# Will this change to a Trainium2 kernel pass its check?

The kernel runs 3 model parts in a row (dcn, ernie, nllbd) on the 8 cores of one Trainium2 chip. It is written with Tile and Bass and kept as a source tree under src/, which a build step joins into one file. The check builds it, runs it in the instruction-level simulator with the race detector on, and compares the outputs with a reference. The source before the change passes.

## The change

~~~diff
--- a/src/common/exchange.py
+++ b/src/common/exchange.py
@@ -51,7 +51,7 @@
             self._send_deferred()
             assert name in self.arrival or not self.kit.long_done, f"{name} is never sent"
             if name not in self.arrival:
-                yield 0.0, 1.0
+                yield 0.0, 1.0, 0.0
         yield from self.kit.clock.until(self.arrival[name], share)
     def swap_pairs(self, name: str, pieces: list) -> None:
         out, sem = self.landings[name], self.sem[name]
--- a/src/common/kit.py
+++ b/src/common/kit.py
@@ -19,6 +19,7 @@
         self.rank = self.tc.nc.sync.partition_id()
         self.parity = self.rank % 2
         self.parity_dve = self.tc.nc.vector.partition_id() % 2
+        self.fill = None
         self.net = None
         self.vec = None
     def enter(self, stage: str) -> None:
--- a/src/common/mm.py
+++ b/src/common/mm.py
@@ -33,9 +33,9 @@
     tokens = ps.shape[0]
     pairs = [(ones[:1, :tokens], row) for row in rows] + [(lhsT(k), weight(k)) for k in range(k_tiles)]
     return accumulate(nc, ps, pairs)
-def scale_rows(kit, weight, k_tiles: int, gain: str) -> None:
+def scale_rows(kit, weight, k_tiles: int, gain: str, multiply) -> None:
     for k in range(k_tiles):
-        kit.nc.scalar.mul(out=weight[:, k, :], in_=weight[:, k, :], mul=kit.vec.col(gain, k))
+        multiply(weight[:, k, :], weight[:, k, :], kit.vec.col(gain, k))
 def warm(kit, microseconds: float) -> None:
     some, n = kit.sb("warm"), 256
     count = int(microseconds / busy(1, n))
--- a/src/common/weave.py
+++ b/src/common/weave.py
@@ -4,20 +4,32 @@
     def until(self, when: float, share: float = 0.0):
         yield 0.0, max(0.0, when - self.now), share
 REST = 2.5
-def weave(clock: Clock, long, fill, warm, at_end) -> None:
+LEAST = 1.8
+class Fill:
+    def __init__(self, clock: Clock, chain):
+        self.clock, self.chain, self.light, self.ready = clock, chain, False, 0.0
+    def spend(self, budget: float, end: float, only_light: bool) -> None:
+        while budget > 0.0 and self.ready < max(end, self.clock.now + 0.1) and not (only_light and not self.light):
+            self.clock.now = max(self.clock.now, self.ready)
+            unit = next(self.chain, None)
+            if unit is None:
+                return
+            busy, gap, *network = unit
+            if network:
+                self.ready = self.clock.now + gap
+            else:
+                budget -= busy + gap
+                self.clock.now += busy + gap
+def weave(clock: Clock, long, fill: Fill, warm, at_end) -> None:
     for busy, gap, *share in long:
         clock.now += busy
-        end, left = clock.now + gap, share[0] if share else 0.0
-        while left > 0.0:
-            unit = next(fill, None)
-            if unit is None:
-                break
-            left -= unit[0] + unit[1]
-            clock.now += unit[0] + unit[1]
+        end = clock.now + gap
+        if share:
+            fill.spend(share[0], end, False)
+        elif gap >= LEAST:
+            fill.spend(gap, end, True)
         warm(end - clock.now - REST)
         clock.now = max(clock.now, end)
     at_end()
-    for busy, gap, *_ in fill:
-        clock.now += busy + gap
-        warm(gap - REST)
+    fill.spend(1e9, 1e9, False)
 
--- a/src/ernie/attention.py
+++ b/src/ernie/attention.py
@@ -45,10 +45,10 @@
     for j, first in [*units, (None, None)]:
         if j is not None:
             probs = probabilities(j, first)
-            yield busy(group * (j + 2), P), 1.8 if c.fills else 0.4
+            yield busy(group * (j + 2), P), 1.0 if c.fills else 0.4
         if before:
             turned(*before)
-            yield busy(group * (before[0] + 1), P), 0.6 if c.fills else 0.2
+            yield busy(group * (before[0] + 1), P), 0.4 if c.fills else 0.2
         if to_mix is not None:
             mixed(to_mix)
             yield busy(to_mix + 1, 2 * P), 0.0
--- a/src/schedule.py
+++ b/src/schedule.py
@@ -3,7 +3,7 @@
 from src.common.kit import Kit
 from src.common.mm import scale_rows, warm
 from src.common.vectors import Vectors
-from src.common.weave import weave
+from src.common.weave import Fill, weave
 from src.dcn import cross, deep, tail
 from src.dcn import enter as dcn_enter
 from src.ernie import attention, mlp, oproj, qkv, rope
@@ -23,7 +23,8 @@
         landings |= {name: outputs.landing(kit, name, blocks) for name, blocks in OUTPUTS.items()}
         with exchange.opened(kit, landings) as kit.net:
             dcn(kit)
-            weave(kit.clock, long_chain(kit), filling_chain(kit), lambda us: warm(kit, us), kit.end_long)
+            kit.fill = Fill(kit.clock, filling_chain(kit))
+            weave(kit.clock, long_chain(kit), kit.fill, lambda us: warm(kit, us), kit.end_long)
             print("CLOCK", [(n, round(t, 1)) for n, t in kit.log], "end", round(kit.clock.now, 1))
         kit.enter("end")
 def dcn(kit) -> None:
@@ -58,7 +59,7 @@
     yield from stage("ernie.norm", ernie_enter.run(kit, kit.ring(0, 4)))
     kit.vec.turn("ernie.cols", kit.ring(6, 1))
     for name in ("wk", "wq", "wv"):
-        scale_rows(kit, kit.sb(f"ernie.{name}"), 8, "ernie_g_a")
+        scale_rows(kit, kit.sb(f"ernie.{name}"), 8, "ernie_g_a", kit.nc.scalar.mul)
     rope.tables(kit, kit.ring(2, 2))
     kit.vec.turn("nllbd.turned", kit.ring(7, 1))
     yield 2.0, 0.0
@@ -67,19 +68,19 @@
     yield from stage("ernie.qkv.a", qkv.run(kit, kit.ring(4, 4), A))
     yield from stage("ernie.attn.a", attention.attend(kit, A, kit.ring(4, 2), kit.ring(6, 1), kit.ring(7, 1)))
     y0.send(1)
-    yield from landed("ernie.mix.in.a", 9.0)
+    yield from landed("ernie.mix.in.a", 9.5)
     kit.net.window(8.0)
     yield from stage("ernie.o.a", oproj.run(kit, high, A))
     y0.send(2)
     for name in ("wg", "wu"):
-        scale_rows(kit, kit.sb(f"ernie.{name}"), 8, "ernie_g_m")
+        scale_rows(kit, kit.sb(f"ernie.{name}"), 8, "ernie_g_m", kit.nc.vector.tensor_scalar_mul)
     kit.vec.cast("nllbd.direct")
-    yield from landed("ernie.h2T.all.a", 9.0)
+    yield from landed("ernie.h2T.all.a", 9.5)
     kit.net.window(12.0)
     yield from stage("ernie.up.a", mlp.up(kit, high, A))
     yield from stage("ernie.down.a", mlp.down(kit, high, A))
     y0.own()
-    yield from landed("ernie.part.in.a", 12.0)
+    yield from landed("ernie.part.in.a", 16.0)
     yield from stage("ernie.out.a", ernie_leave.run(kit, high, A))
     yield from stage("nllbd.in", nllbd_enter.run(kit))
     y0.send(2)
@@ -90,7 +91,7 @@
     yield from stage("nllbd.qkv", narrow.qkv(kit, high))
     yield from stage("nllbd.attn", attend.own(kit, high))
     y0.send(2)
-    yield from landed("nllbd.mix.own", 7.0)
+    yield from landed("nllbd.mix.own", 6.0)
     kit.net.window(18.0)
     yield from stage("nllbd.o", residual.run(kit, high, "o", kit.sb("nllbd.in")))
     yield from stage("nllbd.cq", narrow.norm(kit, high, kit.sb("nllbd.x"), "c"))
@@ -98,7 +99,7 @@
     yield from stage("nllbd.cattn", attend.cross(kit, high))
     y0.send(1)
     y1.send(1)
-    yield from landed("nllbd.mix.cross", 5.0)
+    yield from landed("nllbd.mix.cross", 4.0)
     kit.net.window(14.0)
     yield from stage("nllbd.co", residual.run(kit, high, "co", kit.sb("nllbd.x")))
     yield from stage("nllbd.up", narrow.norm(kit, high, kit.sb("nllbd.x"), "m"))
@@ -106,26 +107,29 @@
     y0.finish()
     y1.own()
     y1.finish()
-    yield from landed("nllbd.hid.all", 9.0)
+    yield from landed("nllbd.hid.all", 6.0)
     kit.net.window(99.0)
     yield from stage("nllbd.down", nllbd_mlp.down(kit, high))
     yield from stage("nllbd.out", nllbd_leave.send(kit))
-    yield from landed("nllbd.last.all", 8.0)
+    yield from landed("nllbd.last.all", 6.0)
     nllbd_leave.finish(kit)
 def filling_chain(kit):
     low, most, landed = kit.ring(0, 4), kit.ring(0, 5), kit.net.landed
-    def stage(name: str, chain):
+    def stage(name: str, chain, light: bool = False):
+        kit.fill.light = light
+        yield 0.0, 0.0
         kit.enter(name)
         yield from chain
     yield from landed("ernie.hT.all.b")
     yield from stage("ernie.qkv.b", qkv.run(kit, low, B))
     yield from stage("ernie.attn.b", attention.attend(kit, B, kit.ring(0, 4), kit.ring(4, 1), kit.ring(5, 1)))
-    yield from stage("nllbd.mem", memory.run(kit, low))
+    yield from stage("nllbd.mem", memory.run(kit, low), light=True)
     yield from landed("ernie.mix.in.b")
     yield from stage("ernie.o.b", oproj.run(kit, most, B))
+    kit.fill.light = True
     yield from landed("ernie.h2T.all.b")
-    yield from stage("ernie.up.b", mlp.up(kit, most, B))
-    yield from stage("ernie.down.b", mlp.down(kit, most, B))
+    yield from stage("ernie.up.b", mlp.up(kit, most, B), light=True)
+    yield from stage("ernie.down.b", mlp.down(kit, most, B), light=True)
     yield from landed("ernie.part.in.b")
     yield from stage("ernie.out.b", ernie_leave.run(kit, most, B))
     kit.enter("end.fill")
~~~

## Review

The change reworks the weave of the long and filling chains, moves one weight scaling to the vector engine and alters time shares. What does src/schedule.py state about the order of stages, the rings used and the sends?

~~~text
$ cat -n src/schedule.py | sed -n '1,80p'
1	from src import plan
2	from src.common import consts, exchange, outputs
3	from src.common.kit import Kit
4	from src.common.mm import scale_rows, warm
5	from src.common.vectors import Vectors
6	from src.common.weave import weave
7	from src.dcn import cross, deep, tail
8	from src.dcn import enter as dcn_enter
9	from src.ernie import attention, mlp, oproj, qkv, rope
10	from src.ernie import enter as ernie_enter
11	from src.ernie import leave as ernie_leave
12	from src.ernie.config import A, B
13	from src.nllbd import attend, memory, narrow, residual
14	from src.nllbd import enter as nllbd_enter
15	from src.nllbd import leave as nllbd_leave
16	from src.nllbd import mlp as nllbd_mlp
17	OUTPUTS = {"out0": 8, "out1.a": A.count} | {f"out1.b{j}": 1 for j in range(B.count)}
18	def run(tc, ins, outs) -> None:
19	    with tc.sbuf_pool(name="sbuf", bufs=1) as sbuf, tc.psum_pool(name="psum", bufs=1) as psum, tc.manual_schedule():
20	        kit = Kit(tc, ins, outs, sbuf, psum, plan.STAGES, plan.slots(), plan.loads())
21	        kit.vec = Vectors(kit, plan.GROUPS)
22	        landings = {name: kit.sb(name)[:] for name in plan.LANDINGS}
23	        landings |= {name: outputs.landing(kit, name, blocks) for name, blocks in OUTPUTS.items()}
24	        with exchange.opened(kit, landings) as kit.net:
25	            dcn(kit)
26	            weave(kit.clock, long_chain(kit), filling_chain(kit), lambda us: warm(kit, us), kit.end_long)
27	            print("CLOCK", [(n, round(t, 1)) for n, t in kit.log], "end", round(kit.clock.now, 1))
28	        kit.enter("end")
29	def dcn(kit) -> None:
30	    consts.make(kit)
31	    dcn_enter.load(kit)
32	    kit.enter("dcn.in")
33	    warm(kit, 5.0)
34	    dcn_enter.turned(kit, kit.ring(1, 4))
35	    warm(kit, 1.0)
36	    kit.vec.turn("dcn.cols", kit.ring(1, 1))
37	    kit.enter("dcn.c0")
38	    cross.run(kit, 0, kit.ring(0, 2))
39	    kit.enter("dcn.d1")
40	    deep.first(kit, kit.ring(2, 4))
41	    kit.enter("dcn.c1")
42	    cross.run(kit, 1, kit.ring(0, 2))
43	    kit.enter("dcn.d2")
44	    deep.second(kit, kit.ring(2, 2))
45	    kit.enter("dcn.d3")
46	    sums = deep.last(kit, kit.ring(4, 4))
47	    kit.enter("dcn.c2")
48	    tail.cross(kit, kit.ring(0, 4))
49	    tail.norm(kit)
50	    tail.finish(kit, sums)
51	def long_chain(kit):
52	    high, landed = kit.ring(6, 2), kit.net.landed
53	    y0 = outputs.Output(kit, "out0", 0, 0, OUTPUTS["out0"], kit.sb("dcn.y")[:])
54	    y1 = outputs.Output(kit, "out1.a", 1, A.cols.start, A.count, kit.sb("ernie.y.a")[:])
55	    def stage(name: str, chain):
56	        kit.enter(name)
57	        yield from chain
58	    yield from stage("ernie.norm", ernie_enter.run(kit, kit.ring(0, 4)))
59	    kit.vec.turn("ernie.cols", kit.ring(6, 1))
60	    for name in ("wk", "wq", "wv"):
61	        scale_rows(kit, kit.sb(f"ernie.{name}"), 8, "ernie_g_a")
62	    rope.tables(kit, kit.ring(2, 2))
63	    kit.vec.turn("nllbd.turned", kit.ring(7, 1))
64	    yield 2.0, 0.0
65	    yield from landed("ernie.hT.all.a")
66	    kit.net.window(12.0)
67	    yield from stage("ernie.qkv.a", qkv.run(kit, kit.ring(4, 4), A))
68	    yield from stage("ernie.attn.a", attention.attend(kit, A, kit.ring(4, 2), kit.ring(6, 1), kit.ring(7, 1)))
69	    y0.send(1)
70	    yield from landed("ernie.mix.in.a", 9.0)
71	    kit.net.window(8.0)
72	    yield from stage("ernie.o.a", oproj.run(kit, high, A))
73	    y0.send(2)
74	    for name in ("wg", "wu"):
75	        scale_rows(kit, kit.sb(f"ernie.{name}"), 8, "ernie_g_m")
76	    kit.vec.cast("nllbd.direct")
77	    yield from landed("ernie.h2T.all.a", 9.0)
78	    kit.net.window(12.0)
79	    yield from stage("ernie.up.a", mlp.up(kit, high, A))
80	    yield from stage("ernie.down.a", mlp.down(kit, high, A))
~~~

The first lines of src/schedule.py showed the long chain up to ernie.down.a. How does src/common/kit.py define enter, ring, sb and the clock, and what do stages do to slots and loads?

~~~text
$ cat -n src/common/kit.py | sed -n '1,80p'
1	from src.common.arena import Arena
2	from src.common.stream import Stream
3	from src.common.weave import Clock
4	SBUF_LIMIT = 207 * 1024
5	def whole(tensor):
6	    return tensor[tuple(slice(None) for _ in tensor.shape)]
7	class Kit:
8	    def __init__(self, tc, ins, outs, sbuf, psum, stages, slots, loads):
9	        self.tc, self.nc = tc, tc.nc
10	        self.ins = {name: whole(t) for name, t in ins.items()}
11	        self.outs = [whole(t) for t in outs]
12	        self.stages = {s.name for s in stages}
13	        self.entered: set[str] = set()
14	        self.clock, self.long_done = Clock(), False
15	        self.arena = Arena(sbuf, psum, slots, stages, SBUF_LIMIT)
16	        self.stream = Stream(self, loads)
17	        self.sb, self.ring = self.arena.sb, self.arena.ring
18	        self.log: list[tuple[str, float]] = []
19	        self.rank = self.tc.nc.sync.partition_id()
20	        self.parity = self.rank % 2
21	        self.parity_dve = self.tc.nc.vector.partition_id() % 2
22	        self.net = None
23	        self.vec = None
24	    def enter(self, stage: str) -> None:
25	        assert stage in self.stages, stage
26	        self.entered.add(stage)
27	        self.log.append((stage, self.clock.now))
28	        self.stream.pump()
29	    def end_long(self) -> None:
30	        self.long_done = True
31	    def born(self, slot: str) -> bool:
32	        return self.arena.slots[slot].born in self.entered
33	    def event(self, name: str, inst=None) -> None:
34	        self.stream.event(name, inst)
~~~

The first lines of src/schedule.py showed that landings and waits pass through kit.net. How does src/common/exchange.py order sends, semaphores, windows and landed, and where does it yield?

~~~text
$ cat -n src/common/exchange.py | sed -n '1,80p'
1	from contextlib import contextmanager
2	from concourse import mybir
3	from concourse.libnrt import get_dma_mask_from_physical
4	from concourse.replica_groups import PhysicalAddress, logical_to_physical_core_id
5	from src.common.dims import CORES, GROUPS
6	POOL = mybir.EngineType.Pool
7	FIXED, RATE = 3.0, 0.15e6
8	ALL_ENGINES = 16
9	def address(arm, rank: int):
10	    logical = arm.logical - arm.logical % CORES + rank
11	    return PhysicalAddress.from_phys(logical_to_physical_core_id(logical, arm.node_id_4), node_id=arm.node_id_4)
12	def target(arm, rank: int) -> dict:
13	    pa = address(arm, rank)
14	    return {"pid": pa.pnc, "routing_id": pa.rid, "dma_engine_mask": get_dma_mask_from_physical(arm.pa.phys, pa.phys)}
15	def incoming(arm, rank: int) -> int:
16	    return get_dma_mask_from_physical(address(arm, rank).phys, arm.pa.phys).bit_count()
17	class Exchange:
18	    def __init__(self, kit, cc, landings: dict):
19	        self.kit, self.cc, self.landings = kit, cc, landings
20	        self.sem = dict(zip(landings, cc.sems, strict=True))
21	        self.arrival: dict[str, float] = {}
22	        self.rings_free, self.window_end = 0.0, 0.0
23	        self.deferred: list = []
24	    def window(self, microseconds: float) -> None:
25	        self.window_end = self.kit.clock.now + microseconds
26	        self._send_deferred()
27	    def _fits(self, name: str) -> bool:
28	        start = max(self.kit.clock.now, self.rings_free)
29	        return self.kit.long_done or start + self.landings[name].nbytes() / RATE < self.window_end
30	    def _send_deferred(self) -> None:
31	        while self.deferred and self._fits(self.deferred[0][0]):
32	            name, src, form = self.deferred.pop(0)
33	            self._broadcast(name, src, False, **form)
34	    def _broadcast(self, name: str, src, fill: bool, **form) -> None:
35	        if fill:
36	            self.deferred.append((name, src, form))
37	            self._send_deferred()
38	            return
39	        out, sem = self.landings[name], self.sem[name]
40	        inc = self.cc.remote_dma_broadcast_einops(out, src, remote_sem=sem, **form)
41	        self.cc.wait_inc(sem, inc, acquire=[out])
42	        start = max(self.kit.clock.now, self.rings_free)
43	        self.rings_free = start + out.nbytes() / RATE
44	        self.arrival[name] = self.rings_free + FIXED
45	    def gather(self, name: str, src, pattern: str, sizes=None, fill: bool = False) -> None:
46	        self._broadcast(name, src, fill, repeat=pattern, sizes=sizes)
47	    def scatter(self, name: str, src, pattern: str, sizes=None, fill: bool = False) -> None:
48	        self._broadcast(name, src, fill, rearrange=pattern, sizes=sizes)
49	    def landed(self, name: str, share: float = 0.0):
50	        while name not in self.arrival:
51	            self._send_deferred()
52	            assert name in self.arrival or not self.kit.long_done, f"{name} is never sent"
53	            if name not in self.arrival:
54	                yield 0.0, 1.0
55	        yield from self.kit.clock.until(self.arrival[name], share)
56	    def swap_pairs(self, name: str, pieces: list) -> None:
57	        out, sem = self.landings[name], self.sem[name]
58	        for arm in self.kit.tc.SwitchCoreId([POOL]):
59	            for piece, src in pieces:
60	                self.cc.remote_dma(piece(out), src, remote_sem=sem, **target(arm, arm.logical % CORES ^ 1))
61	        self.cc.wait_inc(sem, ALL_ENGINES * len(pieces), acquire=[out])
62	    def to_first(self, name: str, piece, src) -> None:
63	        out, sem = self.landings[name], self.sem[name]
64	        for arm in self.kit.tc.SwitchCoreId([POOL]):
65	            rank = arm.logical % CORES
66	            if rank:
67	                self.cc.remote_dma(piece(out, rank), src, remote_sem=sem, **target(arm, 0))
68	        self.rings_free = max(self.kit.clock.now, self.rings_free) + (CORES - 1) * src.nbytes() / RATE
69	    def end_first(self, name: str, pieces: int) -> None:
70	        out, sem = self.landings[name], self.sem[name]
71	        for arm in self.kit.tc.SwitchCoreId([POOL]):
72	            if arm.logical % CORES == 0:
73	                self.cc.wait_inc(sem, pieces * sum(incoming(arm, r) for r in range(1, CORES)), acquire=[out])
74	@contextmanager
75	def opened(kit, landings: dict):
76	    with kit.tc.collective(replica_groups=GROUPS, shared_outs=list(landings.values()), sems=len(landings)) as cc:
77	        yield Exchange(kit, cc, landings)
~~~

Exchange issues broadcast and wait_inc together, and kit.enter records the stage then pumps the stream. How does src/common/arena.py place slots and enforce that two slots sharing bytes have ordered stages?

~~~text
$ cat -n src/common/arena.py | sed -n '1,80p'
1	from dataclasses import dataclass
2	from src.common.dims import BANK, BANKS, P, size_of
3	ALIGN = 32
4	MARGIN = 2.0
5	OVERLAP = 4.0
6	@dataclass(frozen=True)
7	class Stage:
8	    name: str
9	    start: float
10	    end: float
11	    fills: bool = False
12	@dataclass(frozen=True)
13	class Slot:
14	    name: str
15	    shape: tuple
16	    dtype: object
17	    born: str
18	    dies: str
19	    copies: int = 1
20	    @property
21	    def stride(self) -> int:
22	        n = size_of(self.dtype)
23	        for d in self.shape[1:]:
24	            n *= d
25	        return -(-n // ALIGN) * ALIGN
26	    @property
27	    def nbytes(self) -> int:
28	        return self.stride * self.copies
29	def place(slots: list[Slot], stages: list[Stage]) -> tuple[dict[str, int], int]:
30	    at = {s.name: (i, s) for i, s in enumerate(stages)}
31	    life = {}
32	    for s in slots:
33	        (a, born), (b, dies) = at[s.born], at[s.dies]
34	        assert s.name not in life and born.start <= dies.end, s.name
35	        life[s.name] = (a, born, b, dies)
36	    def before(x, y) -> bool:
37	        (_, _, end, dies), (start, born, _, _) = x, y
38	        if dies.fills == born.fills:
39	            return end < start and dies.end <= born.start + OVERLAP
40	        return dies.end + MARGIN <= born.start
41	    def apart(x, y) -> bool:
42	        return before(x, y) or before(y, x)
43	    done: list[tuple[int, int, tuple]] = []
44	    offsets = {}
45	    for slot in sorted(slots, key=lambda s: (-s.nbytes, life[s.name][0], life[s.name][2])):
46	        mine = life[slot.name]
47	        busy = sorted((lo, hi) for lo, hi, other in done if not apart(mine, other))
48	        start = 0
49	        for lo, hi in busy:
50	            if start + slot.nbytes <= lo:
51	                break
52	            start = max(start, hi)
53	        offsets[slot.name] = start
54	        done.append((start, start + slot.nbytes, mine))
55	    return offsets, max(hi for _, hi, _ in done)
56	class Ring:
57	    def __init__(self, arena: "Arena", first: int, count: int):
58	        assert first + count <= BANKS
59	        self.arena, self.first, self.count, self.turn = arena, first, count, 0
60	    def next(self, shape, dtype, name: str = "ps"):
61	        nbytes = size_of(dtype)
62	        for d in shape[1:]:
63	            nbytes *= d
64	        wide = -(-nbytes // BANK)
65	        if self.turn % self.count + wide > self.count:
66	            self.turn = 0
67	        bank = self.first + self.turn % self.count
68	        self.turn = (self.turn + wide) % self.count
69	        return self.arena.bank(bank, shape, dtype, name)
70	class Arena:
71	    def __init__(self, sbuf, psum, slots: list[Slot], stages: list[Stage], limit: int):
72	        self.sbuf, self.psum = sbuf, psum
73	        self.slots = {s.name: s for s in slots}
74	        self.offsets, self.total = place(slots, stages)
75	        assert self.total <= limit, f"the plan takes {self.total} bytes of a partition, {limit} are there"
76	        self.tiles: dict[tuple[str, int], object] = {}
77	    def sb(self, name: str, copy: int = 0):
78	        slot = self.slots[name]
79	        copy %= slot.copies
80	        if (name, copy) not in self.tiles:
~~~

Arena.place decides which slots may share bytes from the plan's stages (their times, their order and whether they fill), and the diff shows no edit to src/plan.py. Which planned start and end times do LONG and FILL in src/plan.py give to the stages that decide slot sharing?

~~~text
$ cat -n src/plan.py | sed -n '1,60p'
1	from dataclasses import replace
2	from src.common import consts
3	from src.common.arena import Stage
4	from src.dcn import plan as dcn
5	from src.ernie import plan as ernie
6	from src.nllbd import plan as nllbd
7	LONG = [
8	    ("dcn.in", 0, 8), ("dcn.c0", 8, 13), ("dcn.d1", 12, 22), ("dcn.c1", 21, 27), ("dcn.d2", 26, 36),
9	    ("dcn.d3", 35, 40), ("dcn.c2", 39, 52), ("ernie.norm", 51, 63), ("ernie.qkv.a", 60, 69),
10	    ("ernie.attn.a", 66, 82), ("ernie.o.a", 79, 100), ("ernie.up.a", 97, 107), ("ernie.down.a", 104, 124),
11	    ("ernie.out.a", 121, 126), ("nllbd.in", 123, 138), ("nllbd.qkv", 135, 139), ("nllbd.attn", 136, 150),
12	    ("nllbd.o", 147, 155), ("nllbd.cq", 152, 161), ("nllbd.cattn", 158, 171), ("nllbd.co", 168, 175),
13	    ("nllbd.up", 172, 191), ("nllbd.down", 188, 193), ("nllbd.out", 190, 235), ("end", 232, 235),
14	]
15	FILL = [
16	    ("ernie.qkv.b", 69, 90), ("ernie.attn.b", 87, 144), ("nllbd.mem", 140, 165), ("ernie.o.b", 162, 201),
17	    ("ernie.up.b", 198, 216), ("ernie.down.b", 213, 232), ("ernie.out.b", 229, 235), ("end.fill", 232, 235),
18	]
19	STAGES = [Stage(*s) for s in LONG] + [Stage(*s, fills=True) for s in FILL]
20	FIRST, LAST = "dcn.in", "end"
21	GROUPS = [*dcn.GROUPS, *ernie.GROUPS, *nllbd.GROUPS]
22	LANDING = "dcn.in"
23	LANDINGS = [s.name for s in (*dcn.landings(LANDING), *ernie.landings(LANDING), *nllbd.landings(LANDING))]
24	def slots():
25	    shared = [*consts.slots(FIRST, LAST, "ernie.qkv.b"), *(slot for group in GROUPS for slot in group.slots())]
26	    return shared + dcn.slots() + dcn.landings(LANDING) + ernie.slots() + ernie.landings(LANDING) + nllbd.slots() + nllbd.landings(LANDING)
27	def loads():
28	    d, e, n = dcn.loads(), ernie.loads(), nllbd.loads()
29	    held = lambda event, *groups: [replace(load, after=event) for group in groups for load in group]
30	    return [
31	        *d["c0"], *d["cols"],
32	        *held("dcn.x", d["d1"][:1]), *d["d1"][1:], *d["c1"], *d["d2"], *d["d3"], *d["rows"], *d["c2"],
33	        *e["cols"], *e["rope"], *e["heads"], *n["vectors"][:1], *e["out"][:2],
34	        *held("ernie.hT.a", e["out"][2:], n["vectors"][1:]),
35	        *held("ernie.mix.a", e["up"]),
36	        *held("ernie.h2T.a", e["down"], n["memory"], n["narrow"]),
37	        *held("nllbd.in", n["own"], n["mlp"][:1]),
38	        *held("nllbd.mix.own", n["cross"], n["mlp"][1:]),
39	    ]
~~~

Slots are declared outside src/plan.py. Which files declare slots, with which birth and death stages, for the ernie part?

~~~text
$ grep -rnE 'Slot\(|slot\(|Stage|LONG|FILL' src/ernie
src/ernie/plan.py:12:        Slot(at("hT"), (P, KD, c.share), BF16, "ernie.norm", "ernie.norm"),
src/ernie/plan.py:13:        Slot(at("raw"), (P, c.tokens), BF16, at("qkv"), at("qkv"), copies=3),
src/ernie/plan.py:14:        Slot(at("rope"), (P, c.tokens), BF16, at("qkv"), at("qkv"), copies=4),
src/ernie/plan.py:15:        Slot(at("vT"), (P, c.tokens), BF16, at("qkv"), at("qkv")),
src/ernie/plan.py:16:        Slot(at("p"), (P, 1, TOKENS) if c.fills else (P, HEADS, c.tokens), BF16, at("attn"), at("attn"), copies=4 if c.fills else 2),
src/ernie/plan.py:17:        Slot(at("pT"), (P, c.first + c.count, HEADS, P), BF16, at("attn"), at("attn"), copies=2),
src/ernie/plan.py:18:        Slot(at("sm"), (P, 3, HEADS), F32, at("attn"), at("attn"), copies=4),
src/ernie/plan.py:19:        Slot(at("mix"), (P, CORES, HEADS, c.share), BF16, at("attn"), at("attn")),
src/ernie/plan.py:20:        Slot(at("x1T"), (P, KD, c.share), F32, at("o"), at("out")),
src/ernie/plan.py:21:        Slot(at("sq"), (P, KD, c.share), BF16, at("o"), at("o")),
src/ernie/plan.py:22:        Slot(at("ms"), (c.share, 1), F32, at("o"), at("o")),
src/ernie/plan.py:23:        Slot(at("diag"), (c.share, c.share), F32, at("o"), at("o")),
src/ernie/plan.py:24:        Slot(at("rstd"), (P, c.share), F32, at("o"), at("o")),
src/ernie/plan.py:25:        Slot(at("h2T"), (P, KD, c.share), BF16, at("o"), at("o")),
src/ernie/plan.py:26:        Slot(at("th"), (P, c.tokens), F32, at("up"), at("up"), copies=2),
src/ernie/plan.py:27:        Slot(at("act"), (P, c.tokens), F32, at("up"), at("up"), copies=2),
src/ernie/plan.py:28:        Slot(at("hidT"), (P, KH, c.tokens), BF16, at("up"), at("down")),
src/ernie/plan.py:29:        Slot(at("part"), (P, CORES, KD, c.share), BF16, at("down"), at("down")),
src/ernie/plan.py:30:        Slot(at("yT"), (P, KD, c.share), BF16, at("out"), at("out")),
src/ernie/plan.py:31:        Slot(at("y"), (c.share, D), BF16, at("out"), "end" if c is A else "end.fill"),
src/ernie/plan.py:38:            Slot(at("hT.all"), (P, CORES, KD, c.share), BF16, born, at("qkv")),
src/ernie/plan.py:39:            Slot(at("mix.in"), (P, CORES, HEADS, c.share), BF16, born, at("o")),
src/ernie/plan.py:40:            Slot(at("h2T.all"), (P, CORES, KD, c.share), BF16, born, at("up")),
src/ernie/plan.py:41:            Slot(at("part.in"), (P, CORES, KD, c.share), BF16, born, at("out")),
src/ernie/plan.py:47:        Slot("ernie.wq", (P, KD, HEADS * P), BF16, "dcn.in", qkv),
src/ernie/plan.py:48:        Slot("ernie.wk", (P, KD, P), BF16, "dcn.in", qkv),
src/ernie/plan.py:49:        Slot("ernie.wv", (P, KD, P), BF16, "dcn.in", qkv),
src/ernie/plan.py:50:        *(Slot(f"ernie.wo.{i}", (P, ALL_HEADS // 4, D), BF16, "dcn.c2" if i < 2 else "ernie.norm", "ernie.o.b") for i in range(4)),
src/ernie/plan.py:51:        Slot("ernie.wg", (P, KD, HIDDEN), BF16, "dcn.c2", "ernie.up.b"),
src/ernie/plan.py:52:        Slot("ernie.wu", (P, KD, HIDDEN), BF16, "dcn.c2", "ernie.up.b"),
src/ernie/plan.py:53:        Slot("ernie.wd", (P, KH, D), BF16, "dcn.c2", last),
src/ernie/plan.py:54:        Slot("ernie.cs", (P, 2, BLOCKS, 64), BF16, "dcn.in", "ernie.norm"),
src/ernie/plan.py:55:        Slot("ernie.cs2", (P, 2, BLOCKS, 64, 2), BF16, "ernie.norm", "ernie.norm"),
src/ernie/plan.py:56:        Slot("ernie.cosT", (P, TOKENS), BF16, "ernie.norm", qkv),
src/ernie/plan.py:57:        Slot("ernie.sinT", (P, TOKENS), BF16, "ernie.norm", qkv),
src/ernie/plan.py:58:        Slot("ernie.y0T", (P, KD, MINE), BF16, "ernie.norm", "ernie.o.b"),
src/ernie/plan.py:59:        Slot("ernie.junk", (P, HALF), BF16, "dcn.c2", "dcn.c2"),
src/ernie/plan.py:60:        Slot("ernie.ss", (P, 2), F32, "dcn.c2", "ernie.norm"),
src/ernie/plan.py:61:        Slot("ernie.diag", (P, MINE), F32, "ernie.norm", "ernie.norm"),
src/ernie/plan.py:62:        Slot("ernie.rstd", (P, MINE), F32, "ernie.norm", "ernie.norm"),
(43 lines in all)
~~~

src/plan.py fixes FILL windows such as nllbd.mem 140 to 165. What do the docs say of tiles at overlapping offsets and of their release?

~~~text
$ grep -rnE 'offset=|overlap|release|manual_schedule|same bytes' docs
(library or docs, not printed)
~~~

The docs search pointed to docs/trainium-docs/programming-models/02-tile.md lines 29 to 55 on hand-placed tiles, cut off at line 48. What does that section say of a write over an older tile that is accessed again later?

~~~text
$ cat -n docs/trainium-docs/programming-models/02-tile.md | sed -n '44,84p'
(library or docs, not printed)
~~~

For tiles placed with offset=, the docs say that Tile holds back a tile's first write until every tile already written on those bytes has been used for the last time. Hazards: up.b or o.b slots on long slots still in use, attn.b ending late. Attention for B has its gaps changed from 1.8 and 0.6 to 1.0 and 0.4. How many units does src/ernie/attention.py yield, and with which banks, tile copies and broadcast calls?

~~~text
$ cat -n src/ernie/attention.py | sed -n '1,66p'
1	from src.common.dims import BF16, CORES, F32, HALF, P, spans
2	from src.common.mm import busy, turn
3	from src.common.softmax import normalise
4	from src.ernie.config import HEADS, SHARE
5	def scores(kit, ps, head: int, j: int) -> None:
6	    nc, width = kit.nc, (j + 1) * P
7	    q, kT = kit.sb("ernie.qT")[:, head, j * P : (j + 1) * P], kit.sb("ernie.kT")
8	    for a, n in spans(width, HALF):
9	        last = a + n == width
10	        if last:
11	            n -= P
12	        if n:
13	            nc.tensor.matmul(ps[:, a : a + n], lhsT=q, rhs=kT[:, a : a + n], start=True, stop=True)
14	        if last:
15	            nc.tensor.matmul(ps[:, j * P : width], lhsT=q, rhs=kT[:, j * P : width], start=True, stop=False)
16	            nc.tensor.matmul(ps[:, j * P : width], lhsT=kit.sb("ident")[:], rhs=kit.sb("mask")[:], start=False, stop=True)
17	def attend(kit, c, for_scores, for_turns, for_mix):
18	    nc, v, mix = kit.nc, kit.sb("ernie.v"), kit.sb(f"ernie.mix.{c.name}")
19	    group = 1 if c.fills else HEADS
20	    def probabilities(j: int, first: int):
21	        at, width = ((j - c.first) * HEADS + first) // group, (j + 1) * P
22	        ps = for_scores.next((P, group, width), F32)
23	        for h in range(group):
24	            scores(kit, ps[:, h, :], first + h, j)
25	        probs = kit.sb(f"ernie.p.{c.name}", at)[:, :, :width]
26	        normalise(kit, ps[:], probs, kit.sb(f"ernie.sm.{c.name}", at))
27	        return probs
28	    def turned(j: int, first: int, probs) -> None:
29	        back = for_turns.next((P, group, j + 1, P), BF16)
30	        for h in range(group):
31	            for i in range(j + 1):
32	                turn(kit, back[:, h, i, :], probs[:, h, i * P : (i + 1) * P], P)
33	        copy = nc.vector.tensor_copy if first else nc.scalar.copy
34	        out = kit.sb(f"ernie.pT.{c.name}", j)[:, : j + 1, first : first + group, :]
35	        copy(out=out.rearrange("p i h t -> p h i t"), in_=back[:])
36	    def mixed(j: int) -> None:
37	        pT, own = kit.sb(f"ernie.pT.{c.name}", j), j - c.first
38	        ps = for_mix.next((P, HEADS, P), F32)
39	        for i in range(j + 1):
40	            nc.tensor.matmul(ps[:], lhsT=v[:, i, :], rhs=pT[:, i, :, :], start=i == 0, stop=i == j)
41	        out = mix[:, :, :, own * SHARE : (own + 1) * SHARE].rearrange("p s h q -> p h s q")
42	        nc.vector.tensor_copy(out=out, in_=ps[:].rearrange("p h (s q) -> p h s q", s=CORES))
43	    units = [(j, first) for j in range(c.first, c.first + c.count) for first in range(0, HEADS, group)]
44	    before, to_mix = None, None
45	    for j, first in [*units, (None, None)]:
46	        if j is not None:
47	            probs = probabilities(j, first)
48	            yield busy(group * (j + 2), P), 1.8 if c.fills else 0.4
49	        if before:
50	            turned(*before)
51	            yield busy(group * (before[0] + 1), P), 0.6 if c.fills else 0.2
52	        if to_mix is not None:
53	            mixed(to_mix)
54	            yield busy(to_mix + 1, 2 * P), 0.0
55	        to_mix = before[0] if before and before[1] + group == HEADS else None
56	        before = (j, first, probs) if j is not None else None
57	    yield 0.0, 0.4
58	    mixed(to_mix)
59	    kit.net.scatter(f"ernie.mix.in.{c.name}", mix[:], "R p S h t -> S p R h t", fill=c.fills)
60	    yield busy(to_mix + 1, 2 * P), 0.0
~~~

Stage ernie.up.b can start only after stage ernie.o.b. What units, gaps and broadcasts does src/ernie/oproj.py yield, and which slots does it touch?

~~~text
$ cat -n src/ernie/oproj.py | sed -n '1,50p'
1	from src.common.dims import ALU, F32, KD, P
2	from src.common.mm import in_units
3	from src.common.norms import end_mean_square, mean_square, spread
4	from src.ernie.config import ALL_HEADS, EPS, HEADS
5	def run(kit, ring, c):
6	    at = lambda name: kit.sb(f"ernie.{name}.{c.name}")
7	    nc, mix, x1T, h2T, rstd = kit.nc, at("mix.in"), at("x1T"), at("h2T"), at("rstd")
8	    wo = [kit.sb(f"ernie.wo.{i}") for i in range(4)]
9	    ps = ring.next((P, KD, c.share), F32)
10	    for n in range(KD):
11	        pairs = [(wo[i // 4][:, i % 4, n * P : (n + 1) * P], mix[:, i // HEADS, i % HEADS, :]) for i in range(ALL_HEADS)]
12	        landed = (lambda inst: kit.event(f"ernie.mix.{c.name}", inst)) if n == 0 else None
13	        yield from in_units(nc, ps[:, n, :], pairs, max(c.share, 54), started=landed)
14	    nc.vector.tensor_tensor(out=x1T[:], in0=ps[:], in1=kit.sb("ernie.y0T")[:, :, c.mine], op=ALU.add)
15	    yield 0.0, 1.2
16	    ps = ring.next((c.share, 1), F32)
17	    mean_square(kit, ps[:], x1T[:], at("sq")[:])
18	    end_mean_square(kit, at("ms")[:], ps[:], EPS)
19	    yield 0.3, 1.2
20	    yield from spread(kit, ring, at("ms")[:], at("diag")[:], rstd[:], slice(0, c.share))
21	    nc.vector.tensor_tensor(out=h2T[:], in0=x1T[:], in1=rstd[:].unsqueeze(1).broadcast_to([P, KD, c.share]), op=ALU.mult)
22	    kit.net.gather(f"ernie.h2T.all.{c.name}", h2T[:], "R p k t -> S p R k t", fill=c.fills)
~~~

Unit lengths and slot sizes need the constants. Which values do src's config files assign to HEADS, HIDDEN, SHARE, TOKENS, A and B?

~~~text
$ grep -rnE '^(P|KD|D|CORES|HALF|BANK|BANKS|HEADS|HIDDEN|SHARE|TOKENS|MEMORY|MEM_BLOCKS|MINE|BLOCKS|ALL_HEADS|KH|A|B|GROUPS)\b.*=|Half\(|^    def |^    (return|first|count|fills|name)|landings|narrow = |-> ' src
src/main.py:3:def input_shard_spec() -> dict[str, tuple]:
src/main.py:4:    return {
src/main.py:17:def tile_stack_dcn_ernie_nllbd_kernel(tc, ins: dict, outs: list) -> None:
src/ernie/config.py:2:BLOCKS = 6
src/ernie/config.py:3:SHARE = 16
src/ernie/config.py:4:MINE = BLOCKS * SHARE
src/ernie/config.py:5:TOKENS = 128 * BLOCKS
src/ernie/config.py:6:HEADS = 2
src/ernie/config.py:8:ALL_HEADS = 16
src/ernie/config.py:9:HIDDEN = 384
src/ernie/config.py:14:    name: str
src/ernie/config.py:15:    first: int
src/ernie/config.py:16:    count: int
src/ernie/config.py:17:    fills: bool
src/ernie/config.py:19:    def cols(self) -> slice:
src/ernie/config.py:22:    def mine(self) -> slice:
src/ernie/config.py:25:    def tokens(self) -> int:
src/ernie/config.py:28:    def share(self) -> int:
src/ernie/config.py:30:A, B = Chunk("a", 0, 2, False), Chunk("b", 2, 4, True)
src/ernie/mlp.py:5:KH = HIDDEN // P
src/ernie/mlp.py:28:            out = part[:, :, n, :].rearrange("p s (j q) -> p j s q", q=SHARE)
src/ernie/mlp.py:30:            copy(out=out, in_=ps[:, n - n0, :].rearrange("p (j s q) -> p j s q", s=CORES, q=SHARE))
src/ernie/mlp.py:32:    kit.net.scatter(f"ernie.part.in.{c.name}", part[:], "R p S n t -> S p R n t", fill=c.fills)
src/ernie/rope.py:4:def load() -> Load:
src/ernie/rope.py:5:    def part(i: int, name: str):
src/ernie/rope.py:6:        return lambda tile: tile[:, i, :, :], lambda kit: kit.ins[name].rearrange("(j p) e -> p j e", p=P)
src/ernie/rope.py:7:    return Load("ernie.cs", (part(0, "ernie_cos"), part(1, "ernie_sin")))
src/ernie/rope.py:8:def tables(kit, ring) -> None:
src/ernie/rope.py:16:                accumulate(nc, ps[:, j, :], [(twice[:, i, first + j, :, :].rearrange("p e b -> p (e b)"), kit.sb("ident")[:])])
src/ernie/rope.py:17:            nc.vector.tensor_copy(out=kit.sb(name)[:, first * P : (first + count) * P], in_=ps[:].rearrange("p a b -> p (a b)"))
src/ernie/rope.py:23:    def finish() -> None:
src/ernie/rope.py:25:        swap = kit.sb("swap")[:].rearrange("p a b -> p (a b)")
src/ernie/rope.py:28:    return finish
src/ernie/plan.py:7:GROUPS = [Group("ernie.cols", "turned", {"ernie_g_a": D, "ernie_g_m": D}, "dcn.in", "ernie.norm", "ernie.o.a")]
src/ernie/plan.py:8:KH = HIDDEN // P
src/ernie/plan.py:9:def chunk_slots(c) -> list[Slot]:
src/ernie/plan.py:11:    return [
src/ernie/plan.py:33:def landings(born: str) -> list[Slot]:
src/ernie/plan.py:43:    return out
src/ernie/plan.py:44:def slots() -> list[Slot]:
(259 lines in all)
~~~

Attn.b now lasts about 19 instead of 27 in fill time, so mem and o.b likely come earlier than their planned windows. What are the shapes and lifetimes in src/nllbd/plan.py for placing x1T.b or sq.b?

~~~text
$ cat -n src/nllbd/plan.py | sed -n '1,50p'
1	from src.common.arena import Slot
2	from src.common.dims import BF16, CORES, D, F32, KD, P
3	from src.common.stream import blocks, runs, whole
4	from src.common.vectors import Group
5	from src.nllbd.config import ALL_HIDDEN, HEADS, HIDDEN, MEM_BLOCKS, MEMORY, TOKENS
6	GROUPS = [
7	    Group("nllbd.turned", "turned", {f"nllbd_b_{n}": P for n in ("q", "k", "cq", "ck")}, "dcn.in", "ernie.norm", "nllbd.cq"),
8	    Group(
9	        "nllbd.direct", "direct", {**{f"nllbd_{v}_{n}": D for n in "acm" for v in "gb"}, "nllbd_b_up": HIDDEN}, "ernie.qkv.a", "ernie.up.a", "nllbd.up"
10	    ),
11	    Group("nllbd.rows", "row", {"nllbd_b_cv": P, "nllbd_b_v": P, "nllbd_b_o": D, "nllbd_b_co": D, "nllbd_b_down": P}, "ernie.qkv.a", "", "nllbd.down"),
12	]
13	KH = HIDDEN // P
14	def slots() -> list[Slot]:
15	    narrow = {"wq": "qkv", "wk": "qkv", "wv": "qkv", "wcq": "cq", "wck": "mem", "wcv": "mem"}
16	    return [Slot(f"nllbd.{n}", (P, KD, P), BF16, "ernie.o.a" if last != "mem" else "ernie.up.a", f"nllbd.{last}") for n, last in narrow.items()] + [
17	        Slot("nllbd.wo", (P, KD, D), BF16, "nllbd.in", "nllbd.o"),
18	        Slot("nllbd.wco", (P, KD, D), BF16, "nllbd.o", "nllbd.co"),
19	        Slot("nllbd.wup", (P, KD, HIDDEN), BF16, "nllbd.in", "nllbd.up"),
20	        Slot("nllbd.wd", (P, CORES, KH, P), BF16, "nllbd.o", "nllbd.down"),
21	        Slot("nllbd.mem", (P, MEM_BLOCKS, D), BF16, "ernie.up.a", "nllbd.mem"),
22	        Slot("nllbd.memT", (P, KD, MEMORY), BF16, "nllbd.mem", "nllbd.mem"),
23	        Slot("nllbd.ckT", (P, MEMORY), BF16, "nllbd.mem", "nllbd.cattn"),
24	        Slot("nllbd.cv", (P, MEM_BLOCKS, P), BF16, "nllbd.mem", "nllbd.cattn"),
25	        Slot("nllbd.x", (TOKENS, D), F32, "nllbd.o", "nllbd.out"),
26	        Slot("nllbd.stat", (TOKENS, 2, 6), F32, "nllbd.in", "nllbd.up"),
27	        Slot("nllbd.mv", (TOKENS, 2), F32, "nllbd.in", "nllbd.up"),
28	        Slot("nllbd.rstd", (TOKENS, 1), F32, "nllbd.in", "nllbd.up"),
29	        Slot("nllbd.h", (TOKENS, D), BF16, "nllbd.in", "nllbd.up"),
30	        Slot("nllbd.hT", (P, KD, TOKENS), BF16, "nllbd.in", "nllbd.up"),
31	        Slot("nllbd.qT", (P, TOKENS), BF16, "nllbd.qkv", "nllbd.cattn"),
32	        Slot("nllbd.kT", (P, TOKENS), BF16, "nllbd.qkv", "nllbd.attn"),
33	        Slot("nllbd.v", (TOKENS, P), BF16, "nllbd.qkv", "nllbd.attn"),
34	        Slot("nllbd.p", (TOKENS, HEADS, MEMORY), BF16, "nllbd.attn", "nllbd.cattn"),
35	        Slot("nllbd.pT", (P, HEADS, MEM_BLOCKS, TOKENS), BF16, "nllbd.attn", "nllbd.cattn"),
36	        Slot("nllbd.sm", (TOKENS, 3, HEADS), F32, "nllbd.attn", "nllbd.cattn"),
37	        Slot("nllbd.mix", (P, TOKENS), BF16, "nllbd.attn", "nllbd.cattn"),
38	        Slot("nllbd.hidT", (P, KH, TOKENS), BF16, "nllbd.up", "nllbd.up"),
39	        Slot("nllbd.last", (TOKENS, P), BF16, "nllbd.down", "nllbd.out"),
40	        Slot("nllbd.y", (TOKENS, D), BF16, "nllbd.out", "nllbd.out"),
41	    ]
42	def landings(born: str) -> list[Slot]:
43	    return [
44	        Slot("nllbd.in", (P, D), BF16, born, "nllbd.o"),
45	        Slot("nllbd.mix.own", (P, CORES, TOKENS), BF16, born, "nllbd.o"),
46	        Slot("nllbd.mix.cross", (P, CORES, TOKENS), BF16, born, "nllbd.co"),
47	        Slot("nllbd.hid.all", (P, CORES, KH, TOKENS), BF16, born, "nllbd.down"),
48	        Slot("nllbd.last.all", (TOKENS, CORES, P), BF16, born, "nllbd.out"),
49	    ]
50	def loads():
~~~

First-fit gives nllbd.wo bytes 0 to 16384, th.b 0, act.b 4096, hidT.b 8192 to 11264, nllbd.y to 13312, then x1T.b 13312 to 15360. Positions of ckT, cv and sq.b stayed open, as did residual.py's body. Does the changed kernel fail on x1T.b over nllbd.wo?

## Verdict

1. The change shortens attention B's gaps (attention.py 48, 51), raises three shares, lowers four and stops charging network waits to them; src/plan.py keeps o.b at 162, after nllbd.o ends at 155.
2. Arena.place thereby lets x1T.b (2048 bytes, born o.b) lie at 13312 to 15360, inside nllbd.wo (0 to 16384). Both being placed by offset, x1T.b's first write waits for wo's last use if wo was written earlier; formerly the slower fill likely kept o.b after nllbd.o.
3. Fill: attn.b about 19.2 instead of 27, with shares of 9.5, 9.5 and 16.0 up to part.in.a, so mem and o.b likely come earlier than their planned windows.
4. mix.in.b is likely sent at a window, arriving about 1.75 + 3.0 later, before the mix.own share of 6.0.
5. That share runs o.b: 8 units of 16 x 0.0328 = 4.2, then the x1T.b write (oproj.py 14), and after 1.2 mean_square. Stage nllbd.o, wo's reader by plan, is emitted afterwards (schedule.py 95). The write waits for a later reader, queued behind work that needs the write: a cycle.
6. Banks: fill 0 to 5, high 6 and 7. th.b, act.b and hidT.b lie on wo, not wd. Early ckT, cv and the vector engine's scaling remain open, weighed lower.

Forecast: deadlock.

## The check

~~~text
tile_stack_dcn_ernie_nllbd.py: 40 modules, 1482 lines
E   concourse.bass_interp.DeadlockException: Deadlock detected!
E   Tile ernie_x1T_b_0_7955 (needed by I-8087, InstTensorTensor from src/ernie/oproj.py:14) is waiting for a slot of tag 'offset=13312 bytes=2048 bufs=1 align_bytes=32' of pool 'sbuf' (bufs=1); live tiles on the bytes of that tag's free slots: nllbd_wo_0_6051.
E   If tiles on the same bytes must be live at the same time, give one of them other bytes, for example with offset= or a larger ring window.
Core 0 deadlocked waiting for tile slot ernie_x1T_b_0_7955 (space=SB, bytes=262144, tag=Some("offset=13312 bytes=2048 bufs=1 align_bytes=32_sbuf_95")) in I-8087
(cores stuck: [0]; every core's waits and its program are in check.log)
1 failed
~~~

## Finding the cause

The build stopped where foreseen: x1T.b at 13312 waits for bytes of nllbd.wo. One possible cure is a plan whose stage times keep this pair apart. Does check.log print the CLOCK line with the stages of the changed kernel, and which other tile waits does it list?

~~~text
$ grep -rnE 'CLOCK|waiting for a slot|live tiles|Deadlock' check.log
45146:E   concourse.bass_interp.DeadlockException: Deadlock detected!
45147:E   Tile ernie_x1T_b_0_7955 (needed by I-8087, InstTensorTensor from src/ernie/oproj.py:14) is waiting for a slot of tag 'offset=13312 bytes=2048 bufs=1 align_bytes=32' of pool 'sbuf' (bufs=1); live tiles on the bytes of that tag's free slots: nllbd_wo_0_6051.
~~~

The log prints no CLOCK line and lists one tile wait, nllbd.wo. At what clock does each later stage enter, above all ernie.o.b, nllbd.o, ernie.up.b and nllbd.down?

~~~text
$ cat -n check.log | sed -n '1,3p'
1	INFO:   [tile-sched] seeded slot tags at schedule_block entry: 160
3	Core 0, ins I-8090, InstActivation from src/common/norms.py:37 deadlocked waiting for instruction I-8087, InstTensorTensor from src/ernie/oproj.py:14 to complete in instruction I-8090
~~~

The CLOCK times: mem 65.8 before out.a 70.8; o.b 89.4 before nllbd.o 96.3; up.b 126.5 before nllbd.down 133.1; down.b 143.1 and out.b 159.4 after nllbd.out. Plan time for ernie.norm is 51 against clock 0. Does a FILL table moved to these times keep the overlapping tiles apart?

The message names ernie.x1T.b at offset 13312, written at oproj.py line 14, waiting for live nllbd.wo. Arena.place lets the two share bytes because src/plan.py ends nllbd.o at 155 and starts ernie.o.b at 162. The emission differs: CLOCK enters ernie.o.b at 89.4 and nllbd.o at 96.3, so the write comes before nllbd.wo's reads in nllbd.o. The shorter gaps in attention.py lines 48 and 51, the share of 16.0 at ernie.part.in.a and the uncharged network waits likely set it off, with FILL left unchanged. The same staleness covers nllbd.mem, ernie.up.b, ernie.down.b and ernie.out.b. The planned end of attn.b is kept after nllbd.in's start, since ernie.mix.b's deferred send likely comes at window(13.0), during nllbd.in.

~~~diff
--- a/src/plan.py
+++ b/src/plan.py
@@ -13,8 +13,8 @@
     ("nllbd.up", 172, 191), ("nllbd.down", 188, 193), ("nllbd.out", 190, 235), ("end", 232, 235),
 ]
 FILL = [
-    ("ernie.qkv.b", 69, 90), ("ernie.attn.b", 87, 144), ("nllbd.mem", 140, 165), ("ernie.o.b", 162, 201),
-    ("ernie.up.b", 198, 216), ("ernie.down.b", 213, 232), ("ernie.out.b", 229, 235), ("end.fill", 232, 235),
+    ("ernie.qkv.b", 69, 90), ("ernie.attn.b", 87, 127), ("nllbd.mem", 117, 125), ("ernie.o.b", 140, 180),
+    ("ernie.up.b", 177, 197), ("ernie.down.b", 194, 213), ("ernie.out.b", 210, 235), ("end.fill", 232, 235),
 ]
 STAGES = [Stage(*s) for s in LONG] + [Stage(*s, fills=True) for s in FILL]
 FIRST, LAST = "dcn.in", "end"
~~~

The build should no longer stop at ernie.x1T.b, because o.b slots born at 140 cannot share with nllbd.wo, which ends at 155. The plan likely stays under 207 KB, and the check likely passes; a second hidden overlap is the remaining risk.

~~~text
tile_stack_dcn_ernie_nllbd.py: 40 modules, 1482 lines
Relative error of output 0 in the simulator: 3.303e-03
Relative error of output 1 in the simulator: 4.630e-03
Relative error of output 2 in the simulator: 5.717e-03
1 passed
~~~

## Why

Arena.place in src/common/arena.py decides which slots may share bytes by the stages in src/plan.py, which the change left alone: nllbd.o ended at 155 and ernie.o.b began at 162. By the CLOCK times noted above, the changed kernel entered ernie.o.b at 89.4 and nllbd.o, the last stage planned for nllbd.wo, at 96.3. The build deadlocked with the write of ernie.x1T.b (src/ernie/oproj.py line 14) waiting while nllbd.wo was live on its bytes. With ernie.o.b planned from 140, the check passed. The runs do not isolate which gap, share or network wait moved ernie.o.b forward, nor which new FILL times were needed. In these runs, this pair failed on shared bytes when ernie.o.b was entered before nllbd.o; a plan keeping the pair apart held.

Read before the verdict: src/schedule.py:1-80, src/common/kit.py:1-80, src/common/exchange.py:1-80, src/common/arena.py:1-80, src/plan.py:1-60, docs/trainium-docs/programming-models/02-tile.md:44-84, src/ernie/attention.py:1-66, src/ernie/oproj.py:1-50, src/nllbd/plan.py:1-50.
